# Will this change to a Trainium2 kernel pass its check?

The kernel runs 3 model parts in a row (tinyllama, hgrn, minicpm2) on the 8 cores of one Trainium2 chip. It is written with Tile and Bass and kept as a source tree under src/, which a build step joins into one file. The check builds it, runs it in the instruction-level simulator with the race detector on, and compares the outputs with a reference. The source before the change passes.

## The change

~~~diff
--- a/src/common/stream.py
+++ b/src/common/stream.py
@@ -1,6 +1,6 @@
 from concourse import mybir
 from src.common.ctx import BF16
-RING = 3
+RING = 6
 class Load:
     def __init__(self, name, first, last, pieces, aside=False):
         self.name, self.first, self.last, self.pieces, self.aside = name, first, last, pieces, aside
--- a/src/hgrn/plan.py
+++ b/src/hgrn/plan.py
@@ -10,9 +10,9 @@
     ("z", 256, "gatesA", "mix", 6), ("z_fullA", 2048, "upA", "proj2"), ("z_halfA", 2304, "upA", "proj2"),
     ("z_fullB", 2048, "upA", "proj2"), ("z_halfB", 2304, "upA", "proj2"), ("z_fullT", 384, "upA", "tail"), ("z_halfT", 448, "upA", "tail"),
     ("z_fullD", 1664, "upA", "mix"), ("z_halfD", 1888, "upA", "mix"),
-    ("xn2", 1024, "proj2", "up3", 4), ("xg2", 512, "proj2", "mix", 4), ("xg2_allA", 4096, "upA", "tail"), ("xg2_allB", 4096, "upA", "scores"),
+    ("xn2", 1024, "gatesA", "up3", 4), ("xg2", 512, "gatesA", "mix", 4), ("xg2_allA", 4096, "upA", "tail"), ("xg2_allB", 4096, "upA", "scores"),
     ("xg2_allT", 768, "upA", "tail"), ("xg2_allD", 3328, "qkv3", "proj3"),
-    ("row4", 512, "proj2", "proj3", 4), ("hid2", 1024, "proj2", "up3", 4),
+    ("row4", 512, "gatesB", "proj3", 4), ("hid2", 1024, "gatesB", "up3", 4),
     ("part2", 4096, "tail", "up3", 3), ("part2T", 768, "tail", "up3"),
     ("recv2A", 4096, "upA", "up3"), ("recv2T", 768, "upA", "qkv3"), ("recv2B", 4096, "qkv3", "up3"), ("recv2D", 3328, "qkv3", "up3"),
     ("y1", 1536, "proj2", "fin3"), ("landing", 4096, "qkv3", "fin3"), ("x3", 100, "proj2", "up3"), ("x3_all", 832, "upA", "qkv3"),
@@ -29,7 +29,7 @@
     Load("wg2", "proj", "gatesB", by_ktiles(KT, 640, 2, lambda ins: [(0, ins["hgrn_w_f"]), (256, ins["hgrn_w_u"]), (448, ins["hgrn_w_y"])])),
     Load("wp2", "proj", "mix", rows_192("hgrn_w_o_own")),
     Load("wgu2", "downB", "proj3", _gate_up),
-    Load("wd2", "gatesB", "up3", by_ktiles(4, 1536, 1, lambda ins: [(0, ins["hgrn_w_mdown"])])),
+    Load("wd2", "downB", "up3", by_ktiles(4, 1536, 1, lambda ins: [(0, ins["hgrn_w_mdown"])])),
 ]
 def join_ends(cx):
     for t in cx.stream.arrived["wg2"]:
--- a/src/minicpm2/plan.py
+++ b/src/minicpm2/plan.py
@@ -27,7 +27,7 @@
     return [(t[:], ins["minicpm2_w_down"].rearrange("(k p) n -> p k n", p=120))]
 LOADS = [
     Load("k_past", "downB", "proj2", _past("minicpm2_k_past")),
-    Load("wq3", "gatesB", "qkv3", by_ktiles(KT, 320, 4, lambda ins: [(at, ins["minicpm2_w_" + x]) for at, x in ((0, "q"), (192, "k"), (256, "v"))])),
+    Load("wq3", "tail", "qkv3", by_ktiles(KT, 320, 4, lambda ins: [(at, ins["minicpm2_w_" + x]) for at, x in ((0, "q"), (192, "k"), (256, "v"))])),
     Load("v_past", "tail", "mix", _past("minicpm2_v_past")),
     Load("wp3", "tail", "proj3", rows_192("minicpm2_w_o_own")),
     Load("wgu3", "qkv3", "up3", by_ktiles(KT, 960, 1, lambda ins: [(0, ins["minicpm2_w_gate"]), (480, ins["minicpm2_w_up"])])),
--- a/src/schedule.py
+++ b/src/schedule.py
@@ -14,10 +14,10 @@
 GROUPS = (
     ("mixA", "mixB", "xg1A", "xg1 sums A", "mixC", "xg1B", "xg1 sums B", "xg1C", "xg1 sums C"),
     (
-        "part1A", "y0gA", "y0g sums A", "part1B", "part1C", "y0gB", "y0g sums B", "zA", "y0gC", "y0g sums C", "zB", "zT",
-        "xg2A", "xg2 sums A", "xg2T", "xg2 sums T", "xg2B", "xg2 sums B", "zD", "part2T", "part2A", "x3",
+        "part1A", "y0gA", "y0g sums A", "part1B", "part1C", "y0gB", "y0g sums B", "zA", "y0gC", "y0g sums C", "xg2A",
+        "xg2 sums A", "zB", "zT", "xg2T", "xg2 sums T", "xg2B", "xg2 sums B", "zD", "part2T", "part2A", "x3",
     ),
-    ("y0", "xg2D", "xg2 sums D", "m", "part2B", "x4", "part2D", "y1AB", "y2", "y1C"),
+    ("xg2D", "xg2 sums D", "m", "y0", "x4", "part2B", "part2D", "y2", "y1AB", "y1C"),
 )
 UP, DOWN = (6, 0, 1, 2), (3, 4, 5)
 ORDERED = {getattr(mybir.EngineType, e) for e in ("PE", "Activation", "DVE", "Pool", "SP")}
@@ -35,15 +35,17 @@
         with tc.manual_schedule(engines=ORDERED):
             start(cx)
             tinyllama(cx)
-            minicpm2(cx, *hgrn(cx))
+            minicpm2(cx, hgrn(cx))
             cx.exchange.finish()
 def start(cx):
     consts.warm(cx)
     consts.identity(cx, "ident", BF16)
     consts.identity(cx, "ident32", F32)
     inputs.load(cx)
-    cx.stream.feed("vec_rows", "wo1", "x_own", "own_rows", "bias_o")
-    cx.stream.feed("wgu1", count=5)
+    cx.stream.feed("vec_rows", "wo1")
+    cx.stream.feed("wgu1", count=4)
+    cx.stream.feed("x_own", "own_rows", "bias_o")
+    cx.stream.feed("wgu1", count=3)
     cx.exchange = Exchange(cx, [[(name, EXCHANGES[name]) for name in group] for group in GROUPS])
 def tinyllama(cx):
     consts.build(cx)
@@ -55,7 +57,7 @@
     gates.prepare(cx)
     a, b, c = (project1.run(cx, chunk, n) for n, chunk in enumerate(ALL))
     cx.stream.hold(some(a, 1))
-    cx.stream.feed("wgu1", count=3)
+    cx.stream.feed("wgu1", count=2)
     go(a, woven)
     some(b, 3)
     up, scale = mlp1.up_by_rows(cx, A, (3, 4, 5)), mlp1.row(cx, A)
@@ -64,26 +66,26 @@
     go(b)
     some(up, 6)
     some(scale, 1)
-    some(c, 3)
+    some(up, 3)
     go(scale)
+    scale = mlp1.row(cx, B)
     some(up, 2)
-    go(c)
-    scale = mlp1.row(cx, B)
-    some(up, 3)
     some(scale, 1)
     some(up, 2)
     go(scale, up)
     up, scale = mlp1.up(cx, B, UP), mlp1.row(cx, C)
     some(up, 1)
+    some(c, 3)
+    some(up, 1)
+    go(c, up)
     some(scale, 1)
-    some(up, 1)
-    go(scale, up, mlp1.down(cx, A, DOWN))
+    go(mlp1.down(cx, A, DOWN), scale)
     up, summed = mlp1.up(cx, C, UP), finish1.reduce(cx, A, 3)
     some(up, 2)
     cx.stream.hold(some(up, 1))
     go(summed)
 def hgrn(cx):
-    cx.stream.feed("k_past", "wgu2")
+    cx.stream.feed("k_past", "wgu2", "wd2")
     p2.join_ends(cx)
     go(mlp1.down(cx, B, DOWN), mlp1.down(cx, C, DOWN))
     gated, summed, turning = gates.run(cx, A, (6, 0, 1, 2, 4)), finish1.reduce(cx, B, 5), cache.turn(cx, (3, 5))
@@ -92,56 +94,46 @@
     go(gated, summed)
     some(turning, 2)
     go(scan.run(cx, A, [A]), finish1.reduce(cx, C, 3))
-    some(turning, 8)
-    gated = gates.run(cx, B, (6, 0, 1, 2, 4))
-    cx.stream.hold(some(gated, 1))
-    cx.stream.feed("wd2", "wq3")
-    go(gated)
-    a, b = project2.run(cx, A, A, 3), project2.run(cx, B, B, 4)
-    gated = gates.run(cx, C, (5, 6, 0, 1, 2))
-    some(a, 1)
-    some(gated, 1)
-    go(scan.run(cx, B, [B]), gated)
-    sent = scan.run(cx, C, [TAIL, BODY])
+    some(turning, 5)
+    a = project2.run(cx, A, A, 3)
+    some(a, 2)
+    go(gates.run(cx, B, (6, 0, 1, 2, 4)), a, scan.run(cx, B, [B]), gates.run(cx, C, (5, 6, 0, 1, 2)))
+    up, sent = mlp2.up(cx, A, (3, 4), early=1), scan.run(cx, C, [TAIL, BODY])
+    some(up, 1)
     some(sent, 1)
-    go(a)
+    scale = mlp2.row(cx, A)
+    some(scale, 1)
     qkv3.prepare(cx)
-    go(turning)
-    some(b, 1)
-    go(project2.run(cx, TAIL, C, 6), b, sent)
-    scale, up = mlp2.row(cx, A), mlp2.up(cx, A, (0, 1), early=1)
+    go(turning, scale, project2.run(cx, TAIL, C, 6), project2.run(cx, B, B, 5), up, sent)
+    few, down, scale = mlp2.few(cx, TAIL, (0, 1)), mlp2.down(cx, A, (2, 3, 4)), mlp2.row(cx, B)
+    cx.stream.hold(some(few, 1))
+    cx.stream.feed("wq3", "v_past", "wp3")
+    go(few, down)
     some(scale, 1)
+    go(finish2.reduce(cx, TAIL, TAIL, 5), scale)
+    up = mlp2.up(cx, B, (0, 1))
     some(up, 1)
-    go(scale, up)
-    few, down = mlp2.few(cx, TAIL, (2, 3)), mlp2.down(cx, A, (4, 5, 6))
-    cx.stream.hold(some(few, 1))
-    cx.stream.feed("v_past", "wp3")
-    go(few, down, finish2.reduce(cx, TAIL, TAIL, 2))
-    scale, up, stored = mlp2.row(cx, B, False), mlp2.up(cx, B, (0, 1)), finish1.store(cx, 5)
-    go(scale)
-    some(up, 1)
-    some(stored, 1)
-    return up, stored
-def minicpm2(cx, b, stored):
+    return up
+def minicpm2(cx, b):
     asking, scored, mixed = qkv3.run(cx), scores.run(cx), mix.run(cx)
     cx.stream.hold(some(asking, 1))
     cx.stream.feed("wgu3")
     go(project2.run(cx, BODY, C, 6), asking)
     some(scored, 1)
     cx.stream.feed("wd3")
-    go(b, scored, mixed, stored)
-    scale, d = mlp2.row(cx, BODY, False), mlp2.up(cx, BODY, (4, 5))
-    go(mlp2.down(cx, B, (4, 5, 6)), finish2.reduce(cx, A, A, 1), scale)
-    some(d, 1)
-    go(project3.run(cx), d, mlp2.down(cx, BODY, (4, 5, 6)), finish2.reduce(cx, B, B, 2))
-    raised, stored = mlp3.up(cx), finish2.store(cx, (A, B), 3)
+    go(b, scored, mixed)
+    scale, d, stored = mlp2.row(cx, BODY), mlp2.up(cx, BODY, (4, 5)), finish1.store(cx, 3)
+    go(scale, d)
+    some(stored, 1)
+    go(project3.run(cx), mlp2.down(cx, B, (4, 5, 6)), mlp2.down(cx, BODY, (4, 5, 6)), stored)
+    raised = mlp3.up(cx)
     some(raised, 12)
-    some(stored, 1)
-    go(raised, mlp3.down(cx))
+    go(finish2.reduce(cx, A, A, 1), raised, finish2.reduce(cx, B, B, 2), mlp3.down(cx))
     last = finish3.run(cx)
     some(last, 1)
-    go(finish2.reduce(cx, BODY, BODY, 3), stored)
-    stored = finish2.store(cx, (C,), 2)
-    some(stored, 1)
-    go(last, stored)
+    ab, d = finish2.store(cx, (A, B), 3), finish2.store(cx, (C,), 4)
+    some(ab, 1)
+    go(finish2.reduce(cx, BODY, BODY, 2))
+    some(d, 1)
+    go(last, ab, d)
 
--- a/src/tinyllama/plan.py
+++ b/src/tinyllama/plan.py
@@ -7,7 +7,7 @@
     ("gain32", 64, "in", "attn"), ("wide", 1536, "in", "attn"), ("table", 1536, "in", "attn"), ("wkv", 4096, "in", "attn"),
     ("raw", 768, "in", "attn", 2), ("both", 1536, "in", "attn", 2), ("turned", 2304, "in", "attn"), ("v", 1152, "in", "attn"),
     ("p", 1536, "in", "attn", 4), ("pT", 1536, "in", "attn", 4),
-    ("mixT", 512, "in", "upB", 3), ("mix_all", 4096, "in", "proj", 3),
+    ("mixT", 512, "in", "upB", 3), ("mix_all", 4096, "in", "upB", 3),
     ("xn1", 1024, "proj", "gatesA", 3), ("xg1", 512, "proj", "gatesA", 3),
     ("xg1_allA", 4096, "in", "upA"), ("xg1_allB", 4096, "in", "upB"), ("xg1_allC", 4096, "in", "upC"),
     ("row2", 512, "upA", "upC", 3), ("hid1A", 1536, "upA", "downA"), ("hid1B", 1536, "upB", "downB"), ("hid1C", 1536, "upC", "downB"),
@@ -41,11 +41,11 @@
 LOADS = [
     Load("gain1", "in", "attn", [([128, KT], _gain)]),
     Load("angles", "in", "attn", [([128, 2, TT, 32], _angles)]),
-    Load("x_own", "in", "proj", [([128, TT, 256], _own)]),
+    Load("x_own", "in", "upB", [([128, TT, 256], _own)]),
     Load("x1", "in", "attn", [([128, 2048], _x_piece(tile)) for tile in range(TT)]),
     Load("raw_kv", "in", "attn", [([128, 2, KT, 64], _kv_piece)]),
     Load("wq", "in", "attn", [([128, 4, 256], _p_major("tinyllama_w_q", 4)(k)) for k in range(0, KT, 4)]),
-    Load("wo1", "in", "proj", by_ktiles(KT, 256, 4, lambda ins: [(0, ins["tinyllama_w_o"])])),
+    Load("wo1", "in", "upB", by_ktiles(KT, 256, 4, lambda ins: [(0, ins["tinyllama_w_o"])])),
     Load("wgu1", "in", "upC", by_ktiles(KT, 2 * HIDDEN + 64, 1, lambda ins: [(0, ins["tinyllama_w_gate"]), (HIDDEN + 64, ins["tinyllama_w_up"])])),
     Load("wd1", "proj", "downB", _down + [([128, 1, 2048], _down_last, _pad)]),
 ]
~~~

## Review

The diff doubles RING from 3 to 6 in src/common/stream.py and reorders the feeds in src/schedule.py. This look follows from the first hunk: what does RING count, which semaphores or queues does it size, and how do feed and hold order a load against the tile memory it fills?

~~~text
$ cat -n src/common/stream.py | sed -n '1,75p'
1	from concourse import mybir
2	from src.common.ctx import BF16
3	RING = 3
4	class Load:
5	    def __init__(self, name, first, last, pieces, aside=False):
6	        self.name, self.first, self.last, self.pieces, self.aside = name, first, last, pieces, aside
7	    def buffers(self):
8	        out = []
9	        for i, (shape, *_) in enumerate(self.pieces):
10	            size = 2
11	            for n in shape[1:]:
12	                size *= n
13	            out.append((f"{self.name}.{i}", size, self.first, self.last))
14	        return out
15	class Stream:
16	    def __init__(self, cx, loads):
17	        self.cx, self.turn, self.gate = cx, 0, None
18	        self.loads = {load.name: load for load in loads}
19	        self.arrived = {load.name: [] for load in loads}
20	        self.ring = [cx.tc.alloc_semaphore(f"weights{i}") for i in range(RING)]
21	    def feed(self, *names, count=None):
22	        for name in names:
23	            todo = self.loads[name].pieces[len(self.arrived[name]) :]
24	            for shape, fill, *prepare in todo[:count]:
25	                self._start(name, shape, fill, *prepare)
26	    def hold(self, instruction):
27	        self.gate = instruction
28	    def _start(self, name, shape, fill, prepare=None):
29	        cx, aside = self.cx, self.loads[name].aside
30	        if aside:
31	            semaphore, queue = cx.tc.alloc_semaphore(f"aside {name}{len(self.arrived[name])}"), cx.nc.scalar
32	        else:
33	            semaphore, queue = self.ring[self.turn % RING], cx.nc.sync
34	            self.turn += 1
35	        tile = cx.tile(f"{name}.{len(self.arrived[name])}", shape, BF16)
36	        parts = fill(cx.ins, tile)
37	        if prepare is not None:
38	            prepare(cx.nc, tile)
39	        with cx.tc.tile_critical(name="load", done={(semaphore, 16 * len(parts)): [tile]}):
40	            section = cx.tc.active_crit_inst
41	            for dst, src in parts:
42	                queue.dma_start(out=dst, in_=src).then_inc(semaphore, 16)
43	        if self.gate is not None and not aside:
44	            how = mybir.DependencyInfo(mybir.DependencyClass.Sync, mybir.DependencyReason.DATA)
45	            cx.tc.add_manual_dep(section, self.gate.ins.name, how, reason="weights held for an exchange")
46	            self.gate = None
47	        self.arrived[name].append(tile)
48	    def ktile(self, name, k, *more):
49	        for tile in [tile for load in (name, *more) for tile in self.arrived[load]]:
50	            if k < tile.shape[1]:
51	                return tile[:, k, :]
52	            k -= tile.shape[1]
53	        raise IndexError((name, k))
54	def by_ktiles(count, columns, chunk, parts):
55	    def piece(k, n):
56	        def fill(ins, t):
57	            out = []
58	            for at, src in parts(ins):
59	                src = src.rearrange("(kt p) n -> p kt n", p=128)[:, k : k + n]
60	                out.append((t[:, :, at : at + src.shape[2]], src))
61	            return out
62	        return [128, n, columns], fill
63	    return [piece(k, min(chunk, count - k)) for k in range(0, count, chunk)]
~~~

RING sizes the list of weights semaphores (line 20) and a load not marked aside takes ring[turn % RING] on nc.sync, one marked aside its own semaphore on nc.scalar, both with a tile from cx.tile (lines 30 to 39). From cx.tile in src/common/ctx.py, imported at line 2: how are tile names turned into addresses, and are lifetimes checked when the tile is made?

~~~text
$ cat -n src/common/ctx.py | sed -n '1,80p'
1	from concourse import mybir
2	BF16, F32, I32 = mybir.dt.bfloat16, mybir.dt.float32, mybir.dt.int32
3	ALU, ACT = mybir.AluOpType, mybir.ActivationFunctionType
4	BANK = 2048
5	class Ctx:
6	    def __init__(self, tc, ins, outs, sbuf, psum, places):
7	        self.tc, self.nc, self.ins, self.outs = tc, tc.nc, ins, outs
8	        self.sbuf, self.psum, self.places = sbuf, psum, places
9	        self.live, self.turns = {}, {}
10	        self.pid = self.nc.sync.partition_id()
11	    def tile(self, name, shape, dtype, chunk=""):
12	        place = name + chunk if name + chunk in self.places else name
13	        offset, step, slots = self.places[place]
14	        turn = self.turns.get(place, 0)
15	        self.turns[place] = turn + 1
16	        size = 2 if dtype == BF16 else 4
17	        for n in shape[1:]:
18	            size *= n
19	        assert size <= step, f"{name}: {size} bytes in a buffer of {step}"
20	        t = self.sbuf.tile(list(shape), dtype, offset=offset + (turn % slots) * step, name=f"{name}{turn}")
21	        self.live[name + chunk] = t
22	        return t
23	    def __getitem__(self, name):
24	        return self.live[name]
25	    def bank(self, shape, dtype, ring):
26	        turn = self.turns.get(ring, 0)
27	        self.turns[ring] = turn + 1
28	        return self.psum.tile(list(shape), dtype, offset=ring[turn % len(ring)] * BANK, name=f"bank{ring[turn % len(ring)]}")
~~~

The stream lines gave RING as a semaphore count and did not show the order of the feeds; the hunks of src/schedule.py reorder them. From that diff: which generator stands where in the file before the change, and which helper calls make the order of engines and the exchange groups?

~~~text
$ cat -n src/schedule.py | sed -n '1,80p'
1	from concourse import bass, mybir
2	from src.common import arena, consts, matmul, vectors
3	from src.common.chunks import A, ALL, B, BODY, C, TAIL
4	from src.common.ctx import BF16, F32, Ctx
5	from src.common.exchange import Exchange
6	from src.common.stream import Stream
7	from src.common.weave import run as go, some
8	from src.tinyllama import plan as p1, inputs, qkv as qkv1, attention, project as project1, mlp as mlp1, finish as finish1
9	from src.hgrn import plan as p2, gates, scan, project as project2, mlp as mlp2, finish as finish2
10	from src.minicpm2 import plan as p3, cache, qkv as qkv3, scores, mix, project as project3, mlp as mlp3, finish as finish3
11	LOADS = vectors.LOADS + p1.LOADS + p2.LOADS + p3.LOADS
12	BUFFERS = consts.BUFFERS + p1.BUFFERS + p2.BUFFERS + p3.BUFFERS + [b for load in LOADS for b in load.buffers()]
13	EXCHANGES = p1.EXCHANGES | p2.EXCHANGES | p3.EXCHANGES
14	GROUPS = (
15	    ("mixA", "mixB", "xg1A", "xg1 sums A", "mixC", "xg1B", "xg1 sums B", "xg1C", "xg1 sums C"),
16	    (
17	        "part1A", "y0gA", "y0g sums A", "part1B", "part1C", "y0gB", "y0g sums B", "zA", "y0gC", "y0g sums C", "zB", "zT",
18	        "xg2A", "xg2 sums A", "xg2T", "xg2 sums T", "xg2B", "xg2 sums B", "zD", "part2T", "part2A", "x3",
19	    ),
20	    ("y0", "xg2D", "xg2 sums D", "m", "part2B", "x4", "part2D", "y1AB", "y2", "y1C"),
21	)
22	UP, DOWN = (6, 0, 1, 2), (3, 4, 5)
23	ORDERED = {getattr(mybir.EngineType, e) for e in ("PE", "Activation", "DVE", "Pool", "SP")}
24	def run(tc, ins, outs):
25	    places = arena.solve(BUFFERS)
26	    with tc.tile_pool(name="arena", bufs=1) as sbuf, tc.psum_pool(name="banks", bufs=1) as psum:
27	        cx = Ctx(tc, dict(ins), outs, sbuf, psum, places)
28	        owned = bass.ds((cx.pid % 6) * 256, 256)
29	        for name in ("hgrn_w_o", "minicpm2_w_o"):
30	            cx.ins[name + "_own"] = cx.ins[name][:, owned]
31	        for name in vectors.OWNED:
32	            cx.ins[name + "_own"] = cx.ins[name][owned]
33	        cx.ins["tinyllama_x_own"] = cx.ins["tinyllama_x"][:, bass.ds(cx.pid * 256, 256)]
34	        cx.stream = Stream(cx, LOADS)
35	        with tc.manual_schedule(engines=ORDERED):
36	            start(cx)
37	            tinyllama(cx)
38	            minicpm2(cx, *hgrn(cx))
39	            cx.exchange.finish()
40	def start(cx):
41	    consts.warm(cx)
42	    consts.identity(cx, "ident", BF16)
43	    consts.identity(cx, "ident32", F32)
44	    inputs.load(cx)
45	    cx.stream.feed("vec_rows", "wo1", "x_own", "own_rows", "bias_o")
46	    cx.stream.feed("wgu1", count=5)
47	    cx.exchange = Exchange(cx, [[(name, EXCHANGES[name]) for name in group] for group in GROUPS])
48	def tinyllama(cx):
49	    consts.build(cx)
50	    qkv1.prepare(cx)
51	    matmul.keep_warm(cx, 7168, 4)
52	    woven = attention.run(cx)
53	    some(woven, 1)
54	    vectors.turn(cx)
55	    gates.prepare(cx)
56	    a, b, c = (project1.run(cx, chunk, n) for n, chunk in enumerate(ALL))
57	    cx.stream.hold(some(a, 1))
58	    cx.stream.feed("wgu1", count=3)
59	    go(a, woven)
60	    some(b, 3)
61	    up, scale = mlp1.up_by_rows(cx, A, (3, 4, 5)), mlp1.row(cx, A)
62	    cx.stream.hold(some(up, 1))
63	    cx.stream.feed("wgu1", "wd1", "wg2", "wp2")
64	    go(b)
65	    some(up, 6)
66	    some(scale, 1)
67	    some(c, 3)
68	    go(scale)
69	    some(up, 2)
70	    go(c)
71	    scale = mlp1.row(cx, B)
72	    some(up, 3)
73	    some(scale, 1)
74	    some(up, 2)
75	    go(scale, up)
76	    up, scale = mlp1.up(cx, B, UP), mlp1.row(cx, C)
77	    some(up, 1)
78	    some(scale, 1)
79	    some(up, 1)
80	    go(scale, up, mlp1.down(cx, A, DOWN))
~~~

Ctx.tile places a tile at offset plus step times turn modulo slots (lines 13 to 20), and Ctx.bank takes ring banks in call order (lines 25 to 28). The diff's GROUPS entries reach Exchange at line 47 of src/schedule.py. From there: who increments and awaits each group's semaphores, and does the order within a group decide anything?

~~~text
$ cat -n src/common/exchange.py | sed -n '1,80p'
1	from concourse import mybir
2	from concourse.replica_groups import get_cc_xor_peer_info
3	from src.common.ctx import F32
4	GROUPS = [list(range(8))]
5	ARMS = 256
6	FROM_ALL = "recv3"
7	DRAM = "dram"
8	SLOTS = 64
9	LOOSE = 6
10	ROWS = "R p f -> S p R f"
11	class Exchange:
12	    def __init__(self, cx, groups):
13	        self.cx, self.groups, self.at, self.todo, self.unread = cx, groups, -1, [], {}
14	        self._open_next()
15	    def _open_next(self):
16	        self.at += 1
17	        if self.at == len(self.groups):
18	            return
19	        cx, group = self.cx, self.groups[self.at]
20	        self.todo = [name for name, _ in group]
21	        self._settle()
22	        landing = [self._landing(*tile) for _, tiles in group for tile in tiles]
23	        slots = SLOTS if self.at == 0 else 2 * len(group)
24	        self.opening = cx.tc.collective(replica_groups=GROUPS, shared_outs=landing, sems=slots, stream=f"group{self.at % 2}")
25	        self.cc = self.opening.__enter__()
26	        self.free = list(self.cc.sems)
27	    def _landing(self, buffer, chunk, shape, dtype):
28	        cx = self.cx
29	        if buffer != DRAM:
30	            tile = cx.tile(buffer, shape, dtype, chunk)
31	            if buffer == FROM_ALL:
32	                cx.nc.gpsimd.memset(tile[:], 0.0)
33	            return tile[:]
34	        cx.live[DRAM + chunk] = cx.nc.dram_tensor(f"landing_{chunk}", list(shape), dtype)
35	        return cx[DRAM + chunk][:, :, :]
36	    def _sent(self, name):
37	        assert self.todo.pop(0) == name, name
38	        if not self.todo:
39	            self.opening.__exit__(None, None, None)
40	            self._open_next()
41	    def _settle(self, loose=LOOSE):
42	        for key in list(self.unread)[: max(len(self.unread) - loose, 0)]:
43	            cc, slot, count, sources = self.unread.pop(key)
44	            cc.wait_inc(slot, count, acquire_for_writing=sources, block_collective=True)
45	    def finish(self):
46	        self._settle(0)
47	    def hold(self, instruction):
48	        cx = self.cx
49	        gate = cx.nc.gpsimd.memset(cx.tile("tiny", [1, 1], F32)[:], 0.0)
50	        how = mybir.DependencyInfo(mybir.DependencyClass.Sync, mybir.DependencyReason.DATA)
51	        cx.tc.add_manual_dep(gate.ins, instruction.ins.name, how, reason="one exchange after the other")
52	    def send(self, name, parts, form="repeat"):
53	        assert self.todo[0] == name, (self.todo, name)
54	        self._settle()
55	        cc, arrived, read = self.cc, self.free.pop(), self.free.pop()
56	        total = 0
57	        for dst, src, pattern in parts:
58	            total += cc.remote_dma_broadcast_einops(dst, src, remote_sem=arrived, local_sem=read, **{form: pattern})
59	        cc.wait_inc(arrived, total, acquire=[dst for dst, _, _ in parts])
60	        count = len(parts) * self.cx.nc.gpsimd.remote_dma_broadcast_local_sem_inc
61	        self.unread[name] = (cc, read, count, [src for _, src, _ in parts])
62	        self._sent(name)
63	    def send_192(self, name, full, half, sent_full, sent_half):
64	        self.send(name, [(full, sent_full, ROWS), (half[0:64, 1:9], sent_half, ROWS), (half[64:128, 0:8], sent_half, ROWS)])
65	    def send_words(self, name, dst, src):
66	        self.send(name, [(dst[:].bitcast(F32), src[:].bitcast(F32), ROWS)])
67	    def send_to_rank0(self, name, dst, slot, src):
68	        assert self.todo[0] == name, (self.todo, name)
69	        cx, cc, arrived = self.cx, self.cc, self.free.pop()
70	        for arm in cx.tc.SwitchCoreId([mybir.EngineType.Pool], n=ARMS):
71	            rank = arm.logical % 8
72	            peer = _route(arm, rank, 0)
73	            for to, what in zip(slot(rank), src):
74	                cc.remote_dma(to, what, remote_sem=arrived, pid=peer.peer_pid, routing_id=peer.peer_routing_id, dma_engine_mask=peer.peer_dma_mask)
75	            if rank == 0:
76	                engines = len(src) * sum(bin(_route(arm, r, 0).peer_dma_mask).count("1") for r in range(8))
77	                cc.wait_inc(arrived, engines, acquire=[dst])
78	        self._sent(name)
79	def _route(arm, sender, receiver):
80	    return get_cc_xor_peer_info(arm.logical - arm.logical % 8 + sender, sender ^ receiver, node_id_4=arm.node_id_4)
~~~

The lines of src/schedule.py gave the order up to mlp1.down for A; its printed part did not show the phases named in the plan hunks. The plan hunks of src/hgrn/plan.py change first phases: how does arena.solve, called at line 25 of src/schedule.py, place buffers, and in which phase order?

~~~text
$ cat -n src/common/arena.py | sed -n '1,60p'
1	import random
2	from src.common.timeline import STAGE
3	LIMIT = 207 * 1024
4	ALIGN = 32
5	TRIES = 4000
6	def solve(buffers):
7	    rows = []
8	    for name, size, first, last, *slots in buffers:
9	        step, slots = -(-size // ALIGN) * ALIGN, slots[0] if slots else 1
10	        rows.append((step * slots, name, STAGE[first], STAGE[last], step, slots))
11	    assert len({r[1] for r in rows}) == len(rows), "two buffers share a name"
12	    tops = []
13	    for seed in range(TRIES):
14	        shuffle = random.Random(seed)
15	        weight = {r[1]: r[0] * (r[3] - r[2] + 2) * shuffle.uniform(0.4, 1.0) for r in rows}
16	        places, top = _place(sorted(rows, key=lambda r: (-weight[r[1]], r[1])))
17	        if top <= LIMIT:
18	            return places
19	        tops.append(top)
20	    raise AssertionError(f"no room: {min(tops)}; needed by stage {_needed(rows)}")
21	def _place(rows):
22	    placed, places = [], {}
23	    for total, name, first, last, step, slots in rows:
24	        at = 0
25	        for low, high in sorted((o, o + t) for o, t, f, l in placed if f <= last and first <= l):
26	            if at + total <= low:
27	                break
28	            at = max(at, high)
29	        placed.append((at, total, first, last))
30	        places[name] = (at, step, slots)
31	    return places, max(o + t for o, t, _, _ in placed)
32	def _needed(rows):
33	    return {stage: sum(r[0] for r in rows if r[2] <= n <= r[3]) for stage, n in STAGE.items()}
~~~

Exchange allocates every landing tile of a group when the group opens (line 22), pops slots from the end of its list, and its send first settles the oldest unread sends beyond six; arena.solve shares bytes of buffers with disjoint stages. The diff also gives mlp2.up the ring (3, 4) with early=1 and keeps mlp2.row. From those calls: which banks do up, row, few and down take, and when do they read them?

~~~text
$ cat -n src/hgrn/mlp.py | sed -n '1,75p'
1	from src.common import glu, matmul, norm, pipeline
2	from src.common.ctx import ACT, ALU, BF16, F32
3	from src.hgrn.config import D, KT, OWNERS
4	def row(cx, whole, on_pool=True):
5	    return norm.gathered_row(cx, cx["sums_allxg2" + whole.name][:OWNERS], D, "row4", (7,), whole.name, on_pool)
6	def up(cx, part, ring, early=0):
7	    x, n = cx["xg2_all" + part.name], part.n
8	    hid = cx.tile("hid2", [128, 4, n], BF16, part.name)
9	    ktiles = [(k, x[:, k // 2, (k % 2) * n : (k % 2) * n + n]) for k in range(KT)]
10	    waiting = []
11	    for i in (0, 2):
12	        ps = cx.bank([128, 2, 2, n], F32, ring)
13	        for j in range(2):
14	            for side in range(2):
15	                at = side * 512 + (i + j) * 128
16	                last = matmul.accumulate(cx, [(ps[:, j, side], lambda k, at=at: cx.stream.ktile("wgu2", k)[:, at : at + 128])], ktiles)
17	        waiting.append((i, ps))
18	        if i >= 2 * early:
19	            for j, ps in waiting:
20	                glu.gated(cx, ps[:], cx["row4" + part.name][:], hid[:, j : j + 2, :])
21	            waiting = []
22	        yield last
23	def down(cx, part, ring):
24	    hid, n = cx["hid2" + part.name], part.n
25	    out = cx.tile("part2", [128, 8, 2, n], BF16, part.name)
26	    cx.nc.gpsimd.memset(out[:, OWNERS:], 0.0)
27	    def weights(s, m, k):
28	        at = s * 256 + m * 128
29	        return cx.stream.ktile("wd2", k)[:, at : at + 128]
30	    used = [hid, *cx.stream.arrived["wd2"]]
31	    pipeline.sums(cx, "down2", [128, 2, n], ring, OWNERS, [(k, hid[:, k, :]) for k in range(4)], weights, used, (out, lambda s: out[:, s]))
32	    yield
33	    _send(cx, part, out)
34	    yield
35	def _send(cx, part, out):
36	    recv = cx["recv2" + part.name]
37	    cx.exchange.send("part2" + part.name, [(recv[:], out[:].rearrange("p s m t -> p s (m t)"), "R p S f -> S p R f")], form="rearrange")
38	def few(cx, part, banks):
39	    nc, x, n, scale = cx.nc, cx["xg2_all" + part.name], part.n, row(cx, part)
40	    hid = cx.tile("hid2", [128, 4, n], BF16, part.name)
41	    ktiles = [(k, x[:, k // 2, (k % 2) * n : (k % 2) * n + n]) for k in range(KT)]
42	    ps = cx.bank([128, 2, 4, n], F32, (banks[0],))
43	    for tile in range(8):
44	        side, i = tile // 4, tile % 4
45	        if tile in (1, 7):
46	            next(scale)
47	        at = side * 512 + i * 128
48	        last = matmul.accumulate(cx, [(ps[:, side, i], lambda k: cx.stream.ktile("wgu2", k)[:, at : at + 128])], ktiles)
49	    by = cx["row4" + part.name][:].unsqueeze(1).to_broadcast([128, 8, n])
50	    pre, side = cx.tile("pre", [128, 2, 4, n], F32), cx.tile("side", [128, 4, n], BF16)
51	    nc.vector.tensor_tensor(out=pre[:].rearrange("p s i t -> p (s i) t"), in0=ps[:].rearrange("p s i t -> p (s i) t"), in1=by, op=ALU.mult)
52	    nc.scalar.activation(out=side[:], in_=pre[:, 0], func=ACT.Silu)
53	    nc.vector.tensor_tensor(out=hid[:], in0=side[:], in1=pre[:, 1], op=ALU.mult)
54	    yield last
55	    out = cx.tile("part2", [128, 8, 2, n], BF16, part.name)
56	    nc.gpsimd.memset(out[:, OWNERS:], 0.0)
57	    ps = cx.bank([128, OWNERS, 2, n], F32, (banks[1],))
58	    for s in range(OWNERS):
59	        for m in range(2):
60	            at = s * 256 + m * 128
61	            matmul.accumulate(cx, [(ps[:, s, m], lambda k: cx.stream.ktile("wd2", k)[:, at : at + 128])], [(k, hid[:, k, :]) for k in range(4)])
62	    nc.vector.tensor_copy(out[:, :OWNERS], ps[:])
63	    _send(cx, part, out)
64	    yield
~~~

The arena lines showed that stages come from STAGE, and Ctx.bank showed that rings are only tuples of bank numbers. The diff weaves mlp2.up over (3, 4), cache.turn over (3, 5), scan.run, finish and project calls. Which files call cx.bank with which ring, how does the weave helper advance generators, and where do yields stand?

~~~text
$ grep -rnE 'cx\.bank\(|yield|^def |STAGE|\.bank\(' src/common
src/common/transpose.py:2:def to_bank(cx, ps, blocks, at=0):
src/common/norm.py:4:def scale_columns(cx, sums, dim):
src/common/norm.py:9:def inverse_root(cx, sums, dim):
src/common/norm.py:15:def rsqrt(cx, x):
src/common/norm.py:28:def row_broadcast(cx, scale, name, ring, chunk="", by=1.0):
src/common/norm.py:30:    ps = cx.bank([128, n], F32, ring)
src/common/norm.py:35:def gathered_row(cx, sums, dim, name, ring, chunk, on_pool=True):
src/common/norm.py:37:    ps = cx.bank([tokens, 1], F32, ring)
src/common/norm.py:46:    yield
src/common/norm.py:48:    yield
src/common/norm.py:49:def square_sums(cx, squares, out, ring):
src/common/norm.py:51:    ps = cx.bank([tokens, 1], F32, ring)
src/common/norm.py:55:def total(cx, parts):
src/common/arena.py:2:from src.common.timeline import STAGE
src/common/arena.py:6:def solve(buffers):
src/common/arena.py:10:        rows.append((step * slots, name, STAGE[first], STAGE[last], step, slots))
src/common/arena.py:21:def _place(rows):
src/common/arena.py:32:def _needed(rows):
src/common/arena.py:33:    return {stage: sum(r[0] for r in rows if r[2] <= n <= r[3]) for stage, n in STAGE.items()}
src/common/stream.py:54:def by_ktiles(count, columns, chunk, parts):
src/common/weave.py:1:def run(*stages):
src/common/weave.py:5:def some(stage, units):
src/common/consts.py:24:def _diagonal(nc, t, value, base, columns):
src/common/consts.py:26:def identity(cx, name, dtype):
src/common/consts.py:30:def warm(cx):
src/common/consts.py:32:def build(cx):
src/common/vectors.py:8:def _rows(ins, t):
src/common/vectors.py:18:def _own_rows(ins, t):
src/common/vectors.py:20:def _clear(nc, t):
src/common/vectors.py:27:def turn(cx):
src/common/vectors.py:28:    nc, ps = cx.nc, cx.bank([128, COUNT], BF16, (7,))
src/common/vectors.py:34:def columns(cx, name, count):
src/common/vectors.py:36:def column(cx, name, n=0):
src/common/chunks.py:5:def within(part, whole):
src/common/matmul.py:2:def accumulate(cx, targets, ktiles, first=True, last=True):
src/common/matmul.py:9:def keep_warm(cx, columns, bank):
src/common/matmul.py:10:    ps = cx.bank([128, 512], F32, (bank,))
src/common/exchange.py:79:def _route(arm, sender, receiver):
src/common/glu.py:2:def silu_scaled(cx, ps, scale, out):
src/common/glu.py:7:def gated(cx, ps, scale, out):
(59 lines in all)
~~~

The ring (3, 5) of cache.turn is unchanged in the diff, but the number of turning steps taken before hgrn's next generators falls from 8 to 5 while mlp2.up now takes (3, 4). From that hunk and the import at line 10 of src/schedule.py: which banks does cache.turn hold across its yields, and what does it write?

~~~text
$ cat -n src/minicpm2/cache.py | sed -n '1,60p'
1	from src.common import transpose
2	from src.common.ctx import BF16
3	from src.minicpm2.config import BLOCKS, PAIRS
4	from src.minicpm2.plan import past
5	def turn(cx, ring):
6	    nc = cx.nc
7	    kT = cx.tile("kT3", [128, PAIRS, 642], BF16)
8	    for j in range(PAIRS):
9	        ps = cx.bank([128, BLOCKS * 128], BF16, ring)
10	        for two in range(2):
11	            blocks = [(k * 128, past(cx, "k_past", 2 * j + two, k)) for k in range(BLOCKS)]
12	            transpose.to_bank(cx, ps, blocks, at=two * 64)
13	        (nc.scalar.copy if j % 2 else nc.vector.tensor_copy)(kT[:, j, 0:640], ps[:])
14	        yield
~~~

cache.turn takes one bank per step of PAIRS steps (lines 8 and 9), and mlp2.up with early=1 leaves its first bank unread until i is 2 (lines 18 to 21); the last grep named src/common/weave.py. Over all of src: what is PAIRS, how many turning steps run where, which calls share the tuples (3, 5) and (3, 4), and how does weave run stages?

~~~text
$ grep -rnE 'turning|PAIRS.*=|\(3, [45]\)|stage\b|stages\b|next\(|islice' src
src/minicpm2/config.py:4:KT, OWNERS, PAIRS, BLOCKS = 12, 6, 12, 5
src/schedule.py:89:    gated, summed, turning = gates.run(cx, A, (6, 0, 1, 2, 4)), finish1.reduce(cx, B, 5), cache.turn(cx, (3, 5))
src/schedule.py:93:    some(turning, 2)
src/schedule.py:95:    some(turning, 8)
src/schedule.py:109:    go(turning)
src/common/arena.py:20:    raise AssertionError(f"no room: {min(tops)}; needed by stage {_needed(rows)}")
src/common/arena.py:33:    return {stage: sum(r[0] for r in rows if r[2] <= n <= r[3]) for stage, n in STAGE.items()}
src/common/weave.py:1:def run(*stages):
src/common/weave.py:2:    for stage in stages:
src/common/weave.py:3:        for _ in stage:
src/common/weave.py:5:def some(stage, units):
src/common/weave.py:8:        out = next(stage, None)
src/common/exchange.py:14:        self._open_next()
src/common/exchange.py:15:    def _open_next(self):
src/common/exchange.py:40:            self._open_next()
src/tinyllama/inputs.py:30:    cx.live["turning"] = []
src/tinyllama/inputs.py:35:        cx["turning"].append(ps)
src/tinyllama/inputs.py:42:    for g, ps in zip(range(0, KT, 4), cx["turning"]):
src/tinyllama/attention.py:7:PAIRS = HEADS // 2
src/hgrn/gates.py:17:            next(scale)
src/hgrn/gates.py:19:            next(scale)
src/hgrn/mlp.py:46:            next(scale)
~~~

The grep showed PAIRS 12, turning as a stage in src/schedule.py (in src/tinyllama/inputs.py the name keys a list of banks), and weave.run finishing each stage in turn; it showed no tuple literal (3, 4) before the change and (3, 5) just for cache.turn. The diff runs turning while the first bank of mlp2.up is unread. In docs: what happens when a tile is taken at an offset whose earlier tile still has readers ahead?

~~~text
$ grep -rnE '([Rr]elease|deadlock|[Oo]verlap|slot).*(tile|wait|read|offset|order|use)' docs
(library or docs, not printed)
~~~

The docs grep pointed to line 48 of 02-tile.md in the programming-models folder: tiles at hand-given offsets may overlap, Tile adds the waits, and the printed part stops before the rule for a late reader. In lines 40 to 64: does an access to the older tile after the newer tile's write wait in a cycle, or read stale bytes?

~~~text
$ cat -n docs/trainium-docs/programming-models/02-tile.md | sed -n '40,64p'
(library or docs, not printed)
~~~

For tiles placed by offset=, line 48 of that page has a first write wait for the last use of tiles written before it on the same bytes; line 62 names a compile deadlock, that of a single instruction whose input tile and output tile are different tiles with the same bytes. What remains is whether mlp2.up starts on bank 3: over all of src, can any slice or other ring advance the count of (3, 4), and which bank calls touch banks 3 to 5?

~~~text
$ grep -rnE 'bank\(|ring\[|banks\[|UP\[|DOWN\[|cx\.turns|self\.turns' src
src/minicpm2/mix.py:7:    ps = cx.bank([128, BLOCKS, ROWS], BF16, (0,))
src/minicpm2/mix.py:9:        transpose.to_bank(cx, ps[:, k, :], [(0, p[:, k * 128 : k * 128 + 128])])
src/minicpm2/mix.py:12:    new = cx.bank([SEQS, ROWS], BF16, (1,))
src/minicpm2/mix.py:13:    transpose.to_bank(cx, new, [(0, spread[:])])
src/minicpm2/mix.py:18:    out = cx.bank([128, 6, 64], F32, (6,))
src/minicpm2/mix.py:32:    ps = cx.bank([64, 6, 128], BF16, (0,))
src/minicpm2/mix.py:34:        transpose.to_bank(cx, ps[:, q, :], [(0, m4[:, q, :])])
src/minicpm2/mlp.py:8:    gate, lift = (cx.bank([SEQS, HIDDEN], F32, (n,)) for n in (4, 5))
src/minicpm2/mlp.py:16:    ps = cx.bank([120, 4, SEQS], BF16, (6,))
src/minicpm2/mlp.py:18:        transpose.to_bank(cx, ps[:, k, :], [(0, hid[:, k * 120 : k * 120 + 120])])
src/minicpm2/mlp.py:23:    ps = cx.bank([128, 384], F32, (0,))
src/minicpm2/project.py:8:    banks = [cx.bank([128, SEQS], F32, (1 + m,)) for m in range(2)]
src/minicpm2/project.py:9:    targets = [(banks[m][:], lambda k, m=m: cx.stream.ktile("wp3", k)[:, m * 128 : m * 128 + 128]) for m in range(2)]
src/minicpm2/project.py:16:        nc.vector.scalar_tensor_tensor(out=xn[:, m, :], in0=banks[m][:], scalar=DEPTH, in1=y[:, m, TAIL.lo : TAIL.lo + TAIL.n], op0=ALU.mult, op1=ALU.add)
src/minicpm2/finish.py:9:    ps = cx.bank([128, 384], F32, (1,))
src/minicpm2/cache.py:9:        ps = cx.bank([128, BLOCKS * 128], BF16, ring)
src/minicpm2/cache.py:12:            transpose.to_bank(cx, ps, blocks, at=two * 64)
src/minicpm2/scores.py:6:    ps = cx.bank([ROWS, 1024], F32, (2,))
src/minicpm2/qkv.py:27:    ps = cx.bank([SEQS, 320], F32, (0,))
src/minicpm2/qkv.py:49:    ps = cx.bank([64, 4, SEQS], BF16, (1,))
src/minicpm2/qkv.py:51:        transpose.to_bank(cx, ps[:, n, :], [(0, turned[:, n].rearrange("t s e -> t (s e)"))])
src/common/transpose.py:2:def to_bank(cx, ps, blocks, at=0):
src/common/norm.py:30:    ps = cx.bank([128, n], F32, ring)
src/common/norm.py:37:    ps = cx.bank([tokens, 1], F32, ring)
src/common/norm.py:51:    ps = cx.bank([tokens, 1], F32, ring)
src/common/ctx.py:9:        self.live, self.turns = {}, {}
src/common/ctx.py:14:        turn = self.turns.get(place, 0)
src/common/ctx.py:15:        self.turns[place] = turn + 1
src/common/ctx.py:25:    def bank(self, shape, dtype, ring):
src/common/ctx.py:26:        turn = self.turns.get(ring, 0)
src/common/ctx.py:27:        self.turns[ring] = turn + 1
src/common/ctx.py:28:        return self.psum.tile(list(shape), dtype, offset=ring[turn % len(ring)] * BANK, name=f"bank{ring[turn % len(ring)]}")
src/common/stream.py:33:            semaphore, queue = self.ring[self.turn % RING], cx.nc.sync
src/common/vectors.py:28:    nc, ps = cx.nc, cx.bank([128, COUNT], BF16, (7,))
src/common/matmul.py:10:    ps = cx.bank([128, 512], F32, (bank,))
src/common/pipeline.py:4:    banks = [cx.bank(shape, F32, (b,)) for b in ring[: min(len(ring), units)]]
src/common/pipeline.py:12:            bank = banks[u % len(banks)]
src/common/residual.py:7:    ps = cx.bank([128, n], F32, ring)
src/common/residual.py:22:    ps = cx.bank([1, n], F32, (7,))
src/common/residual.py:32:        ps = cx.bank([128, 256], BF16, ring)
(61 lines in all)
~~~

The printed 40 of 61 lines show no other ring that advances the tuple (3, 4); the rest stayed unseen, among them those of hgrn and tinyllama, so a start on bank 3 is very likely. The open question for the check is whether the first bank of mlp2.up blocks the remaining turning steps, as the wait rule for overlapping tiles implies.

## Verdict

1. The diff starts mlp2.up for A on ring (3, 4) with early=1, takes one step, and later runs go(turning, scale, ..., up, sent). Before, turning had ended (src/schedule.py line 109) before mlp2.up was built, on (0, 1).
2. In src/hgrn/mlp.py lines 11 to 22, early=1 leaves the first bank unread until i is 2, in the second step. src/common/ctx.py lines 25 to 28 give that bank as 3 if (3, 4) has count 0; the tuple grep over src/ shows no earlier (3, 4).
3. src/common/weave.py lines 1 to 3 finish each stage in turn. PAIRS is 12 and 2 + 5 turning steps are done, so 5 remain, and they use both banks of (3, 5). src/minicpm2/cache.py lines 8 to 13 thus write bank 3 before up's second step.
4. A first write waits for the last use of earlier tiles on those bytes (Tile page line 48). That use is glu.gated, issued after turning, under manual_schedule with PE, Activation and DVE ordered: a cycle.
5. RING 6 widens the semaphore list (src/common/stream.py lines 20 and 33); no harm was seen, but the semaphore total was not counted.
6. Open: arena room for longer lifetimes, the later project1 for C, and the exchange reorder against its senders. The bank cycle weighs most.

Forecast: deadlock.

## The check

~~~text
tile_stack_tinyllama_hgrn_minicpm2.py: 42 modules, 1564 lines
E   concourse.bass_interp.DeadlockException: Deadlock detected!
E   Tile bank3_2991 (needed by I-2992, InstMatmult from src/common/transpose.py:6) is waiting for a slot of tag 'offset=6144 bytes=2048 bufs=1 align_bytes=32' of pool 'banks' (bufs=1); all of that tag's slots are held by bank3_2894.
E   If the tiles on a line above must be live at the same time, raise bufs= for their tag or give some of them another tag.
E   If tiles on the same bytes must be live at the same time, give one of them other bytes, for example with offset= or a larger ring window.
Core 0 deadlocked waiting for tile slot bank3_2991 (space=PSUM, bytes=262144, tag=Some("offset=6144 bytes=2048 bufs=1 align_bytes=32_banks_98")) in I-2992
(cores stuck: [0]; every core's waits and its program are in check.log)
1 failed
~~~

## Finding the cause

The output names bank3_2991, wanted by a transpose in src/common/transpose.py line 6, held by bank3_2894. Whether the holder is the first bank of mlp2.up was not shown. In check.log: which instructions wrote and read bank3_2894, and what waits on its release?

~~~text
$ grep -rnE 'bank3_2894|bank3_2991|bank4_2|hgrn/mlp.py:(16|20)|Circular|cycle' check.log
17778:Core 0 deadlocked waiting for tile slot bank3_2991 (space=PSUM, bytes=262144, tag=Some("offset=6144 bytes=2048 bufs=1 align_bytes=32_banks_98")) in instruction I-2992
20211:I-2084:  PE Matmult no_sync_deps=[I-2081] out=[sym_ap(bank4_2066)] in=[sym_ap(hid10_1274), sym_ap(wd1.00_965)] start_tensor_calc=True stop_tensor_calc=False tile_size=(128, 128) tile_position=(0, 0)  layer=timed_kernel
20212:I-2085:  PE Matmult no_sync_deps=[I-2084] out=[sym_ap(bank4_2066)] in=[sym_ap(hid10_1274), sym_ap(wd1.10_970)] start_tensor_calc=False stop_tensor_calc=False tile_size=(128, 128) tile_position=(0, 0)  layer=timed_kernel
20213:I-2086:  PE Matmult no_sync_deps=[I-2085] out=[sym_ap(bank4_2066)] in=[sym_ap(hid10_1274), sym_ap(wd1.20_975)] start_tensor_calc=False stop_tensor_calc=False tile_size=(128, 128) tile_position=(0, 0)  layer=timed_kernel
20214:I-2087:  PE Matmult no_sync_deps=[I-2086] out=[sym_ap(bank4_2066)] in=[sym_ap(hid10_1274), sym_ap(wd1.30_980)] start_tensor_calc=False stop_tensor_calc=False tile_size=(128, 128) tile_position=(0, 0)  layer=timed_kernel
20215:I-2088:  PE Matmult no_sync_deps=[I-2087] out=[sym_ap(bank4_2066)] in=[sym_ap(hid10_1274), sym_ap(wd1.40_985)] start_tensor_calc=False stop_tensor_calc=False tile_size=(128, 128) tile_position=(0, 0)  layer=timed_kernel
20216:I-2089:  PE Matmult no_sync_deps=[I-2088] out=[sym_ap(bank4_2066)] in=[sym_ap(hid10_1274), sym_ap(wd1.50_990)] start_tensor_calc=False stop_tensor_calc=True tile_size=(128, 128) tile_position=(0, 0)  layer=timed_kernel
20217:I-2090:  PE Matmult no_sync_deps=[I-2089] out=[sym_ap(bank4_2066)] in=[sym_ap(hid10_1274), sym_ap(wd1.00_965)] start_tensor_calc=True stop_tensor_calc=False tile_size=(128, 128) tile_position=(0, 0)  layer=timed_kernel
20218:I-2091:  PE Matmult no_sync_deps=[I-2090] out=[sym_ap(bank4_2066)] in=[sym_ap(hid10_1274), sym_ap(wd1.10_970)] start_tensor_calc=False stop_tensor_calc=False tile_size=(128, 128) tile_position=(0, 0)  layer=timed_kernel
20219:I-2092:  PE Matmult no_sync_deps=[I-2091] out=[sym_ap(bank4_2066)] in=[sym_ap(hid10_1274), sym_ap(wd1.20_975)] start_tensor_calc=False stop_tensor_calc=False tile_size=(128, 128) tile_position=(0, 0)  layer=timed_kernel
20220:I-2093:  PE Matmult no_sync_deps=[I-2092] out=[sym_ap(bank4_2066)] in=[sym_ap(hid10_1274), sym_ap(wd1.30_980)] start_tensor_calc=False stop_tensor_calc=False tile_size=(128, 128) tile_position=(0, 0)  layer=timed_kernel
20221:I-2094:  PE Matmult no_sync_deps=[I-2093] out=[sym_ap(bank4_2066)] in=[sym_ap(hid10_1274), sym_ap(wd1.40_985)] start_tensor_calc=False stop_tensor_calc=False tile_size=(128, 128) tile_position=(0, 0)  layer=timed_kernel
20222:I-2095:  PE Matmult no_sync_deps=[I-2094] out=[sym_ap(bank4_2066)] in=[sym_ap(hid10_1274), sym_ap(wd1.50_990)] start_tensor_calc=False stop_tensor_calc=True tile_size=(128, 128) tile_position=(0, 0)  update:S[down1_filled]++1 layer=timed_kernel
[cut]
~~~

The change is now in src/schedule.py, and the transposing stage and mlp2.up meet in hgrn. From the output's bank 3 and the hunk at hgrn: in which exact order do the steps stand between some(up, 1) and the last step of up, and which generators use banks there?

~~~text
$ cat -n src/schedule.py | sed -n '86,140p'
86	    go(summed)
87	def hgrn(cx):
88	    cx.stream.feed("k_past", "wgu2", "wd2")
89	    p2.join_ends(cx)
90	    go(mlp1.down(cx, B, DOWN), mlp1.down(cx, C, DOWN))
91	    gated, summed, turning = gates.run(cx, A, (6, 0, 1, 2, 4)), finish1.reduce(cx, B, 5), cache.turn(cx, (3, 5))
92	    some(gated, 2)
93	    some(summed, 1)
94	    go(gated, summed)
95	    some(turning, 2)
96	    go(scan.run(cx, A, [A]), finish1.reduce(cx, C, 3))
97	    some(turning, 5)
98	    a = project2.run(cx, A, A, 3)
99	    some(a, 2)
100	    go(gates.run(cx, B, (6, 0, 1, 2, 4)), a, scan.run(cx, B, [B]), gates.run(cx, C, (5, 6, 0, 1, 2)))
101	    up, sent = mlp2.up(cx, A, (3, 4), early=1), scan.run(cx, C, [TAIL, BODY])
102	    some(up, 1)
103	    some(sent, 1)
104	    scale = mlp2.row(cx, A)
105	    some(scale, 1)
106	    qkv3.prepare(cx)
107	    go(turning, scale, project2.run(cx, TAIL, C, 6), project2.run(cx, B, B, 5), up, sent)
108	    few, down, scale = mlp2.few(cx, TAIL, (0, 1)), mlp2.down(cx, A, (2, 3, 4)), mlp2.row(cx, B)
109	    cx.stream.hold(some(few, 1))
110	    cx.stream.feed("wq3", "v_past", "wp3")
111	    go(few, down)
112	    some(scale, 1)
113	    go(finish2.reduce(cx, TAIL, TAIL, 5), scale)
114	    up = mlp2.up(cx, B, (0, 1))
115	    some(up, 1)
116	    return up
117	def minicpm2(cx, b):
118	    asking, scored, mixed = qkv3.run(cx), scores.run(cx), mix.run(cx)
119	    cx.stream.hold(some(asking, 1))
120	    cx.stream.feed("wgu3")
121	    go(project2.run(cx, BODY, C, 6), asking)
122	    some(scored, 1)
123	    cx.stream.feed("wd3")
124	    go(b, scored, mixed)
125	    scale, d, stored = mlp2.row(cx, BODY), mlp2.up(cx, BODY, (4, 5)), finish1.store(cx, 3)
126	    go(scale, d)
127	    some(stored, 1)
128	    go(project3.run(cx), mlp2.down(cx, B, (4, 5, 6)), mlp2.down(cx, BODY, (4, 5, 6)), stored)
129	    raised = mlp3.up(cx)
130	    some(raised, 12)
131	    go(finish2.reduce(cx, A, A, 1), raised, finish2.reduce(cx, B, B, 2), mlp3.down(cx))
132	    last = finish3.run(cx)
133	    some(last, 1)
134	    ab, d = finish2.store(cx, (A, B), 3), finish2.store(cx, (C,), 4)
135	    some(ab, 1)
136	    go(finish2.reduce(cx, BODY, BODY, 2))
137	    some(d, 1)
138	    go(last, ab, d)
~~~

The output names only banks 3 tiles, so one possible cure is a bank that nothing else takes while mlp2.up waits. From the stages of go in hgrn: which banks do scan, project2, residual, norm and the other hgrn stages take, by the ring passed to them?

~~~text
$ grep -rnE 'bank\(|sums\(cx|ring|banks|row_broadcast|square_sums|gathered_row|yield|residual\.' src/hgrn
src/hgrn/gates.py:8:def run(cx, chunk, banks):
src/hgrn/gates.py:12:    scale = norm.gathered_row(cx, cx["sums_ally0g" + chunk.name][:OWNERS], D, "row3", (7,), chunk.name, on_pool=False)
src/hgrn/gates.py:13:    for (name, at), bank in zip(COLUMNS.items(), banks):
src/hgrn/gates.py:14:        ps[name] = cx.bank([128, n], F32, (bank,))
src/hgrn/gates.py:23:        yield last
src/hgrn/mlp.py:5:    return norm.gathered_row(cx, cx["sums_allxg2" + whole.name][:OWNERS], D, "row4", (7,), whole.name, on_pool)
src/hgrn/mlp.py:6:def up(cx, part, ring, early=0):
src/hgrn/mlp.py:12:        ps = cx.bank([128, 2, 2, n], F32, ring)
src/hgrn/mlp.py:22:        yield last
src/hgrn/mlp.py:23:def down(cx, part, ring):
src/hgrn/mlp.py:31:    pipeline.sums(cx, "down2", [128, 2, n], ring, OWNERS, [(k, hid[:, k, :]) for k in range(4)], weights, used, (out, lambda s: out[:, s]))
src/hgrn/mlp.py:32:    yield
src/hgrn/mlp.py:34:    yield
src/hgrn/mlp.py:38:def few(cx, part, banks):
src/hgrn/mlp.py:42:    ps = cx.bank([128, 2, 4, n], F32, (banks[0],))
src/hgrn/mlp.py:54:    yield last
src/hgrn/mlp.py:57:    ps = cx.bank([128, OWNERS, 2, n], F32, (banks[1],))
src/hgrn/mlp.py:64:    yield
src/hgrn/project.py:8:    ps = cx.bank([128, 2, n], F32, (bank,))
src/hgrn/project.py:14:    yield last
src/hgrn/project.py:15:    residual.gather(cx, chunk, kept(cx, chunk, ps, "hgrn_g_m", "xg2", "xn2"), "xg2")
src/hgrn/project.py:16:    yield
src/hgrn/project.py:17:    residual.send_sums(cx, chunk, "xg2")
src/hgrn/project.py:18:    yield
src/hgrn/finish.py:8:    residual.reduce_received(cx, cx["recv2" + part.name], old, y[:, :, part.lo : part.lo + part.n], (bank,))
src/hgrn/finish.py:11:    yield
src/hgrn/finish.py:17:    norm.square_sums(cx, sq[:], x3[0:24, 48:50].bitcast(F32), (7,))
src/hgrn/finish.py:22:    yield from residual.store(cx, "y1" + "".join(chunk.name for chunk in chunks), cols, cx.outs[1][lo : lo + 128 * len(cols)], OWNERS, (bank,))
src/hgrn/scan.py:19:        yield
~~~

The hgrn lines put turning, project2 on 6 and 5 and the rows on 7 between the two steps of mlp2.up, and show scan with no bank call; the printed matches in check.log are for bank3_2991 and bank4_2066, none for bank3_2894. In check.log: which instructions touch bank3_2894 itself, and on which operands?

~~~text
$ grep -rnE bank3_2894 check.log
24172:E   Tile bank3_2991 (needed by I-2992, InstMatmult from src/common/transpose.py:6) is waiting for a slot of tag 'offset=6144 bytes=2048 bufs=1 align_bytes=32' of pool 'banks' (bufs=1); all of that tag's slots are held by bank3_2894.
~~~

The hgrn listing names residual.gather, kept and send_sums in project2 but not their banks. A cure that puts the first bank of mlp2.up on 4 needs bank 4 free until go ends it. In src/common and through project2: which ring do residual, gathered rows and square sums take?

~~~text
$ grep -rnE 'residual\.[a-z_]+\(|square_sums\(|row_broadcast\(|kept\(|def prepare|cx\.bank\(\[1, n\]|, \([0-9], ?[0-9]?\)|\(ring|ring\)' src
src/minicpm2/mix.py:7:    ps = cx.bank([128, BLOCKS, ROWS], BF16, (0,))
src/minicpm2/mix.py:12:    new = cx.bank([SEQS, ROWS], BF16, (1,))
src/minicpm2/mix.py:18:    out = cx.bank([128, 6, 64], F32, (6,))
src/minicpm2/mix.py:32:    ps = cx.bank([64, 6, 128], BF16, (0,))
src/minicpm2/mlp.py:16:    ps = cx.bank([120, 4, SEQS], BF16, (6,))
src/minicpm2/mlp.py:23:    ps = cx.bank([128, 384], F32, (0,))
src/minicpm2/project.py:19:    norm.square_sums(cx, sq[:], x4[0:SEQS, 48:50].bitcast(F32), (3,))
src/minicpm2/finish.py:9:    ps = cx.bank([128, 384], F32, (1,))
src/minicpm2/cache.py:5:def turn(cx, ring):
src/minicpm2/cache.py:9:        ps = cx.bank([128, BLOCKS * 128], BF16, ring)
src/minicpm2/scores.py:6:    ps = cx.bank([ROWS, 1024], F32, (2,))
src/minicpm2/qkv.py:4:def prepare(cx):
src/minicpm2/qkv.py:27:    ps = cx.bank([SEQS, 320], F32, (0,))
src/minicpm2/qkv.py:49:    ps = cx.bank([64, 4, SEQS], BF16, (1,))
src/schedule.py:91:    gated, summed, turning = gates.run(cx, A, (6, 0, 1, 2, 4)), finish1.reduce(cx, B, 5), cache.turn(cx, (3, 5))
src/schedule.py:101:    up, sent = mlp2.up(cx, A, (3, 4), early=1), scan.run(cx, C, [TAIL, BODY])
src/schedule.py:108:    few, down, scale = mlp2.few(cx, TAIL, (0, 1)), mlp2.down(cx, A, (2, 3, 4)), mlp2.row(cx, B)
src/schedule.py:114:    up = mlp2.up(cx, B, (0, 1))
src/schedule.py:125:    scale, d, stored = mlp2.row(cx, BODY), mlp2.up(cx, BODY, (4, 5)), finish1.store(cx, 3)
src/common/norm.py:28:def row_broadcast(cx, scale, name, ring, chunk="", by=1.0):
src/common/norm.py:30:    ps = cx.bank([128, n], F32, ring)
src/common/norm.py:37:    ps = cx.bank([tokens, 1], F32, ring)
src/common/norm.py:47:    row_broadcast(cx, scale, name, ring, chunk, by)
src/common/norm.py:49:def square_sums(cx, squares, out, ring):
src/common/norm.py:51:    ps = cx.bank([tokens, 1], F32, ring)
src/common/ctx.py:25:    def bank(self, shape, dtype, ring):
src/common/ctx.py:26:        turn = self.turns.get(ring, 0)
src/common/ctx.py:28:        return self.psum.tile(list(shape), dtype, offset=ring[turn % len(ring)] * BANK, name=f"bank{ring[turn % len(ring)]}")
src/common/vectors.py:28:    nc, ps = cx.nc, cx.bank([128, COUNT], BF16, (7,))
src/common/pipeline.py:4:    banks = [cx.bank(shape, F32, (b,)) for b in ring[: min(len(ring), units)]]
src/common/residual.py:5:def reduce_received(cx, received, residual, out, ring):
src/common/residual.py:7:    ps = cx.bank([128, n], F32, ring)
src/common/residual.py:22:    ps = cx.bank([1, n], F32, (7,))
src/common/residual.py:28:def store(cx, name, cols, out, owners, ring):
src/common/residual.py:32:        ps = cx.bank([128, 256], BF16, ring)
src/tinyllama/inputs.py:10:    nc, ps = cx.nc, cx.bank([128, 2 * TT, 128], BF16, (5,))
src/tinyllama/mlp.py:9:    return norm.gathered_row(cx, cx["sums_allxg1" + chunk.name][:], D, "row2", (7,), chunk.name)
src/tinyllama/mlp.py:20:def up_by_rows(cx, chunk, ring):
src/tinyllama/mlp.py:35:def up(cx, chunk, ring):
src/tinyllama/mlp.py:40:        ps = cx.bank([128, 2, 2, n], F32, ring)
(61 lines in all)
~~~

The printed lines show bank 7 for residual line 22 and for the gathered rows of src/hgrn/mlp.py line 5, and no bank 4 user but mlp2.up itself inside that go. The holder's operands remain unseen: bank3_2894 appears just in the message. In check.log: what are the instructions numbered near the holder and near I-2992?

~~~text
$ grep -rnE '(^|\[35m)I-(2894|2895|2896|2942|2943|2989|2991):' check.log
(nothing)
~~~

The ring grep printed calls but not how project2 keeps its bank between its steps. From the call project2.run(cx, A, A, 3) at line 98 of src/schedule.py: is its bank 3 read before the second step ends, so that it cannot be the holder or block mlp2.up?

~~~text
$ cat -n src/hgrn/project.py | sed -n '1,40p'
1	from src.common import matmul, residual
2	from src.common.chunks import within
3	from src.common.ctx import F32
4	from src.tinyllama.project import kept
5	def run(cx, chunk, whole, bank):
6	    nc, n = cx.nc, chunk.n
7	    y = cx["y0" + whole.name][:, :, within(chunk, whole)]
8	    ps = cx.bank([128, 2, n], F32, (bank,))
9	    nc.tensor.matmul(ps[:], lhsT=cx["ident"][:], rhs=y, start=True, stop=False)
10	    for m in range(2):
11	        nc.tensor.matmul(ps[:, m], lhsT=cx.stream.arrived["bias_o"][0][:, m * 128 : m * 128 + 128], rhs=cx["ones_row"][:, :n], start=False, stop=False)
12	    targets = [(ps[:, m], lambda k, m=m: cx.stream.ktile("wp2", k)[:, m * 128 : m * 128 + 128]) for m in range(2)]
13	    last = matmul.accumulate(cx, targets, ktiles(cx["z_full" + chunk.name], cx["z_half" + chunk.name]), first=False)
14	    yield last
15	    residual.gather(cx, chunk, kept(cx, chunk, ps, "hgrn_g_m", "xg2", "xn2"), "xg2")
16	    yield
17	    residual.send_sums(cx, chunk, "xg2")
18	    yield
19	def ktiles(full, half):
20	    return [(k, full[:, k, :]) for k in range(8)] + [(8 + j, half[:, 2 * j + 1, :]) for j in range(4)]
~~~

Lines 8 to 16 of src/hgrn/project.py show bank 3 of project2 for A passed to kept in the second step, so some(a, 2) issues it before mlp2.up starts; that bank is not the holder. The open question is whether swapping the two banks of mlp2.up for A clears the scheduler's wait and whether the rest of the change then passes.

The scheduler reports bank3_2991, wanted by a transpose of src/common/transpose.py line 6, waiting for bank3_2894. The holder is most likely the first bank of mlp2.up for A: at src/schedule.py line 101 the ring (3, 4) gives bank 3 first, and early=1 leaves it unread until the second step (src/hgrn/mlp.py lines 11 to 22). Between the two steps, go at line 107 runs turning to its end first. With 2 + 5 of 12 steps done, the next steps, counted from 0, are 7 on bank 5 and 8 on bank 3. Step 8 waits for glu.gated, which stands in the second step of up, behind turning on the ordered engines. The ring (3, 4) together with moving turning behind some(up, 1) sets it off.

~~~diff
--- a/src/schedule.py
+++ b/src/schedule.py
@@ -98,7 +98,7 @@
     a = project2.run(cx, A, A, 3)
     some(a, 2)
     go(gates.run(cx, B, (6, 0, 1, 2, 4)), a, scan.run(cx, B, [B]), gates.run(cx, C, (5, 6, 0, 1, 2)))
-    up, sent = mlp2.up(cx, A, (3, 4), early=1), scan.run(cx, C, [TAIL, BODY])
+    up, sent = mlp2.up(cx, A, (4, 3), early=1), scan.run(cx, C, [TAIL, BODY])
     some(up, 1)
     some(sent, 1)
     scale = mlp2.row(cx, A)
~~~

The build should get past bank 3: mlp2.up holds bank 4, which no printed stage of that go takes, and reaches bank 3 after turning has ended. The check will likely pass, though arena lifetimes and exchange order in the change were not all followed.

~~~text
tile_stack_tinyllama_hgrn_minicpm2.py: 42 modules, 1564 lines
E   concourse.bass_interp.DeadlockException: Deadlock detected!
E   Tile p30_3803 (needed by I-3807, InstActivation from src/common/softmax.py:14) is waiting for a slot of tag 'offset=172448 bytes=1312 bufs=1 align_bytes=32' of pool 'arena' (bufs=1); live tiles on the bytes of that tag's free slots: y00_1900, y01_2368, y02_2507.
E   If tiles on the same bytes must be live at the same time, give one of them other bytes, for example with offset= or a larger ring window.
Core 0 deadlocked waiting for tile slot p30_3803 (space=SB, bytes=167936, tag=Some("offset=172448 bytes=1312 bufs=1 align_bytes=32_arena_95")) in I-3807
(cores stuck: [0]; every core's waits and its program are in check.log)
1 failed
~~~

The swap cleared bank 3; the build now stops at p30_3803 on bytes where y00, y01 and y02 still live. The diff moves finish1.store behind go(b, scored, mixed). Over src: which stages are declared for y0 and p3, which lines use y0, and in what order do the stages run?

~~~text
$ grep -rnE '"y0"|"p3"|"y0" \+|"y1"|STAGE|"up3"|"scores"|x4_all|"m_all"' src
src/minicpm2/mix.py:6:    nc, p, new_v = cx.nc, cx["p3"], cx["new_v"]
src/minicpm2/mlp.py:7:    h, scale = gained(cx, cx["x4_all"], "minicpm2_g_m", "h4")
src/minicpm2/project.py:7:    nc, y = cx.nc, cx["y1"]
src/minicpm2/project.py:20:    cx.exchange.send_words("x4", cx["x4_all"], x4)
src/minicpm2/plan.py:6:    ("kT3", PAIRS * 642 * 2, "gatesA", "scores"),
src/minicpm2/plan.py:9:    ("qz", 1880, "proj2", "scores"), ("own3", 48, "proj2", "mix"), ("spread3", 48, "mix", "mix"),
src/minicpm2/plan.py:10:    ("p3", 1284, "scores", "mix"), ("pT3", 720, "mix", "mix"), ("p_new", 144, "proj2", "mix"),
src/minicpm2/plan.py:13:    ("xn3", 192, "proj3", "proj3"), ("sq3", 96, "proj3", "proj3"), ("x4", 100, "proj2", "fin3"), ("x4_all", 832, "qkv3", "fin3"),
src/minicpm2/plan.py:14:    ("h4", KT * 24 * 2, "up3", "up3"), ("side3", 960, "up3", "up3"), ("hid3", 960, "up3", "up3"), ("hidT3", 192, "up3", "up3"),
src/minicpm2/plan.py:15:    ("part3", 768, "up3", "fin3"), ("y2", 768, "fin3", "fin3"), ("recv3", 6144, "qkv3", "fin3"),
src/minicpm2/plan.py:33:    Load("wgu3", "qkv3", "up3", by_ktiles(KT, 960, 1, lambda ins: [(0, ins["minicpm2_w_gate"]), (480, ins["minicpm2_w_up"])])),
src/minicpm2/plan.py:34:    Load("wd3", "scores", "up3", [([120, 4, 1536], _down)]),
src/minicpm2/plan.py:38:    "x4": [("x4_all", "", [128, 8, 50], BF16)],
src/minicpm2/finish.py:4:    nc, x = cx.nc, cx["x4_all"]
src/minicpm2/scores.py:10:    p = cx.tile("p3", [ROWS, 642], BF16)
src/schedule.py:20:    ("xg2D", "xg2 sums D", "m", "y0", "x4", "part2B", "part2D", "y2", "y1AB", "y1C"),
src/common/arena.py:2:from src.common.timeline import STAGE
src/common/arena.py:10:        rows.append((step * slots, name, STAGE[first], STAGE[last], step, slots))
src/common/arena.py:33:    return {stage: sum(r[0] for r in rows if r[2] <= n <= r[3]) for stage, n in STAGE.items()}
src/common/timeline.py:10:    "qkv3", "scores", "mix", "proj3",
src/common/timeline.py:11:    "up3", "fin3",
src/common/timeline.py:13:STAGE = {name: n for n, name in enumerate(NAMES)}
src/tinyllama/plan.py:15:    ("y0", 512, "upC", "qkv3", 3), ("y0g", 512, "upC", "tail", 3),
src/tinyllama/plan.py:66:EXCHANGES["y0"] = [("dram", "y0", [8, 128, 768], BF16)]
src/tinyllama/finish.py:6:    y = cx.tile("y0", [128, 2, n], BF16, chunk.name)
src/tinyllama/finish.py:15:    yield from residual.store(cx, "y0", [cx["y0" + chunk.name] for chunk in ALL], cx.outs[0], 8, (bank,))
src/hgrn/gates.py:4:COLUMNS = {"f0": 0, "u0": 256, "f1u1": 128, "y0": 448, "y1": 512}
src/hgrn/gates.py:25:    glu.silu_scaled(cx, ps["y0"][:], row[:], sides[0][:])
src/hgrn/gates.py:26:    glu.silu_scaled(cx, ps["y1"][64:128], row[64:128], sides[1][:])
src/hgrn/project.py:7:    y = cx["y0" + whole.name][:, :, within(chunk, whole)]
src/hgrn/plan.py:13:    ("xn2", 1024, "gatesA", "up3", 4), ("xg2", 512, "gatesA", "mix", 4), ("xg2_allA", 4096, "upA", "tail"), ("xg2_allB", 4096, "upA", "scores"),
src/hgrn/plan.py:15:    ("row4", 512, "gatesB", "proj3", 4), ("hid2", 1024, "gatesB", "up3", 4),
src/hgrn/plan.py:16:    ("part2", 4096, "tail", "up3", 3), ("part2T", 768, "tail", "up3"),
src/hgrn/plan.py:17:    ("recv2A", 4096, "upA", "up3"), ("recv2T", 768, "upA", "qkv3"), ("recv2B", 4096, "qkv3", "up3"), ("recv2D", 3328, "qkv3", "up3"),
src/hgrn/plan.py:18:    ("y1", 1536, "proj2", "fin3"), ("landing", 4096, "qkv3", "fin3"), ("x3", 100, "proj2", "up3"), ("x3_all", 832, "upA", "qkv3"),
src/hgrn/plan.py:32:    Load("wd2", "downB", "up3", by_ktiles(4, 1536, 1, lambda ins: [(0, ins["hgrn_w_mdown"])])),
src/hgrn/finish.py:6:    y = cx.live.get("y1") or cx.tile("y1", [128, 2, 384], BF16)
src/hgrn/finish.py:20:    y, lo = cx["y1"], chunks[0].lo
src/hgrn/finish.py:22:    yield from residual.store(cx, "y1" + "".join(chunk.name for chunk in chunks), cols, cx.outs[1][lo : lo + 128 * len(cols)], OWNERS, (bank,))
~~~

The same deadlock text names y00 to y02 as live; finish1.store in the diff is their likely last reader. From the import of finish as finish1 at line 8 of src/schedule.py: what do store and reduce read from y0, and which scratch tiles does store take?

~~~text
$ cat -n src/tinyllama/finish.py | sed -n '1,40p'
1	from src.common import residual
2	from src.common.chunks import ALL
3	from src.common.ctx import ACT, BF16
4	def reduce(cx, chunk, bank):
5	    nc, n = cx.nc, chunk.n
6	    y = cx.tile("y0", [128, 2, n], BF16, chunk.name)
7	    residual.reduce_received(cx, cx["recv1" + chunk.name], cx["xn1" + chunk.name][:], y[:], (bank,))
8	    residual.gather(cx, chunk, residual.with_gain(cx, chunk, y[:], "hgrn_g_a", "y0g"), "y0g")
9	    sq = cx.tile("sq", [128, 2, n], BF16, "y0g" + chunk.name)
10	    nc.scalar.activation(out=sq[:], in_=y[:], func=ACT.Square)
11	    yield
12	    residual.send_sums(cx, chunk, "y0g")
13	    yield
14	def store(cx, bank):
15	    yield from residual.store(cx, "y0", [cx["y0" + chunk.name] for chunk in ALL], cx.outs[0], 8, (bank,))
~~~

y0 ends at qkv3 in src/tinyllama/plan.py line 15 while p3 starts at scores, and finish1.store, now behind go(b, scored, mixed), hands y0 to residual.store. From that call: in which step does store read y0, and which staging tiles does it take, so that the stage y0 must reach is known?

~~~text
$ cat -n src/common/residual.py | sed -n '1,55p'
1	from concourse import mybir
2	from src.common import vectors
3	from src.common.ctx import ACT, ALU, BF16, F32
4	from src.common.exchange import DRAM, ROWS
5	def reduce_received(cx, received, residual, out, ring):
6	    nc, n = cx.nc, received.shape[2]
7	    ps = cx.bank([128, n], F32, ring)
8	    for r in range(8):
9	        nc.tensor.matmul(ps[:], lhsT=cx["ident"][:], rhs=received[:, r, :], start=r == 0, stop=r == 7)
10	    nc.vector.tensor_tensor(out=out, in0=ps[:].rearrange("p (m t) -> p m t", m=2), in1=residual, op=ALU.add)
11	def with_gain(cx, chunk, x, gain, name):
12	    n = chunk.n
13	    sent = cx.tile(name, [128, 2, n], BF16)
14	    g = vectors.columns(cx, gain, 2).unsqueeze(2).to_broadcast([128, 2, n])
15	    cx.nc.vector.tensor_tensor(out=sent[:], in0=x, in1=g, op=ALU.mult)
16	    return sent
17	def gather(cx, chunk, sent, name):
18	    every = cx[name + "_all" + chunk.name]
19	    cx.exchange.send(name + chunk.name, [(every[:], sent[:].rearrange("p m t -> p (m t)"), ROWS)])
20	def send_sums(cx, chunk, name):
21	    nc, n, sq = cx.nc, chunk.n, cx["sq" + name + chunk.name]
22	    ps = cx.bank([1, n], F32, (7,))
23	    for m in range(2):
24	        nc.tensor.matmul(ps[:], lhsT=cx["ones"][:], rhs=sq[:, m, :], start=m == 0, stop=m == 1)
25	    sums = cx.tile("sums", [1, n], F32)
26	    nc.vector.tensor_copy(sums[:], ps[:])
27	    cx.exchange.send(f"{name} sums {chunk.name}", [(cx["sums_all" + name + chunk.name][:], sums[:], "R p f -> S (R p) f")])
28	def store(cx, name, cols, out, owners, ring):
29	    nc, groups = cx.nc, len(cols)
30	    own = cx.tile("y_own", [128, groups, 256], BF16)
31	    for g, part in enumerate(cols):
32	        ps = cx.bank([128, 256], BF16, ring)
33	        for m in range(2):
34	            nc.tensor.transpose(ps[:, m * 128 : m * 128 + 128], part[:, m], cx["ident"][:])
35	        nc.scalar.copy(own[:, g, :], ps[:])
36	    sent = own[:].rearrange("p g c -> p (g c)")
37	    if DRAM + name in cx.live:
38	        every = cx[DRAM + name]
39	        cx.exchange.send_to_rank0(name, every[:, :, :], lambda r: [every[r]], [sent])
40	        out = out.rearrange("(g p) (r c) -> g r p c", p=128, r=owners)
41	        src = [every[:owners, :, g * 256 : g * 256 + 256] for g in range(groups)]
42	    else:
43	        every = cx["landing" + name]
44	        cx.exchange.send_to_rank0(name, every[:], lambda r: [every[:, r]], [sent])
45	        out = out.rearrange("(g p) (r c) -> g p r c", p=128, r=owners)
46	        src = [every[:, :owners, g * 256 : g * 256 + 256] for g in range(groups)]
47	    yield
48	    for arm in cx.tc.SwitchCoreId([mybir.EngineType.SP], n=128):
49	        if arm.logical % 8 == 0:
50	            for g in range(groups):
51	                nc.sync.dma_start(out=out[g], in_=src[g])
52	    yield
~~~

The stage of y0 stands at line 15 of src/tinyllama/plan.py, printed above. Further names there may also be read in the delayed store or reached late by the delayed project1 for C. From that file: which other buffers of lines 5 to 25 end near the moved readers, and which does residual.store stage into?

~~~text
$ cat -n src/tinyllama/plan.py | sed -n '1,68p'
1	from src.common.chunks import ALL
2	from src.common.ctx import BF16, F32
3	from src.common.stream import Load, by_ktiles
4	from src.tinyllama.config import HIDDEN, KT, TT
5	BUFFERS = [
6	    ("junk", 4096, "in", "attn"), ("h1", 12288, "in", "attn"),
7	    ("gain32", 64, "in", "attn"), ("wide", 1536, "in", "attn"), ("table", 1536, "in", "attn"), ("wkv", 4096, "in", "attn"),
8	    ("raw", 768, "in", "attn", 2), ("both", 1536, "in", "attn", 2), ("turned", 2304, "in", "attn"), ("v", 1152, "in", "attn"),
9	    ("p", 1536, "in", "attn", 4), ("pT", 1536, "in", "attn", 4),
10	    ("mixT", 512, "in", "upB", 3), ("mix_all", 4096, "in", "upB", 3),
11	    ("xn1", 1024, "proj", "gatesA", 3), ("xg1", 512, "proj", "gatesA", 3),
12	    ("xg1_allA", 4096, "in", "upA"), ("xg1_allB", 4096, "in", "upB"), ("xg1_allC", 4096, "in", "upC"),
13	    ("row2", 512, "upA", "upC", 3), ("hid1A", 1536, "upA", "downA"), ("hid1B", 1536, "upB", "downB"), ("hid1C", 1536, "upC", "downB"),
14	    ("part1", 4096, "downA", "gatesB", 3), ("recv1A", 4096, "upA", "upC"), ("recv1B", 4096, "upA", "gatesA"), ("recv1C", 4096, "upA", "gatesA"),
15	    ("y0", 512, "upC", "qkv3", 3), ("y0g", 512, "upC", "tail", 3),
16	    ("y0g_allA", 4096, "upA", "gatesA"), ("y0g_allB", 4096, "upA", "gatesB"), ("y0g_allC", 4096, "upA", "gatesB"),
17	]
18	def _p_major(name, chunk):
19	    def piece(k):
20	        def fill(ins, t):
21	            return [(t[:], ins[name].rearrange("(p kt) n -> p kt n", kt=KT)[:, k : k + chunk])]
22	        return fill
23	    return piece
24	def _kv_piece(ins, t):
25	    return [(t[:, i], ins["tinyllama_w_" + x].rearrange("(p kt) n -> p kt n", kt=KT)) for i, x in enumerate("kv")]
26	def _down_last(ins, t):
27	    return [(t[0:64, 0], ins["tinyllama_w_down"][640:704])]
28	def _pad(nc, t):
29	    nc.vector.memset(t[64:128, 0], 0.0)
30	_down = by_ktiles(5, 2048, 1, lambda ins: [(0, ins["tinyllama_w_down"][0:640])])
31	def _x_piece(tile):
32	    def fill(ins, t):
33	        return [(t[:], ins["tinyllama_x"][tile * 128 : tile * 128 + 128])]
34	    return fill
35	def _gain(ins, t):
36	    return [(t[:], ins["tinyllama_g_a"].rearrange("(p kt) -> p kt", kt=KT))]
37	def _angles(ins, t):
38	    return [(t[:, i], ins["tinyllama_" + x].rearrange("(t p) e -> p t e", p=128)) for i, x in enumerate(("cos", "sin"))]
39	def _own(ins, t):
40	    return [(t[:], ins["tinyllama_x_own"].rearrange("(t p) d -> p t d", p=128))]
41	LOADS = [
42	    Load("gain1", "in", "attn", [([128, KT], _gain)]),
43	    Load("angles", "in", "attn", [([128, 2, TT, 32], _angles)]),
44	    Load("x_own", "in", "upB", [([128, TT, 256], _own)]),
45	    Load("x1", "in", "attn", [([128, 2048], _x_piece(tile)) for tile in range(TT)]),
46	    Load("raw_kv", "in", "attn", [([128, 2, KT, 64], _kv_piece)]),
47	    Load("wq", "in", "attn", [([128, 4, 256], _p_major("tinyllama_w_q", 4)(k)) for k in range(0, KT, 4)]),
48	    Load("wo1", "in", "upB", by_ktiles(KT, 256, 4, lambda ins: [(0, ins["tinyllama_w_o"])])),
49	    Load("wgu1", "in", "upC", by_ktiles(KT, 2 * HIDDEN + 64, 1, lambda ins: [(0, ins["tinyllama_w_gate"]), (HIDDEN + 64, ins["tinyllama_w_up"])])),
50	    Load("wd1", "proj", "downB", _down + [([128, 1, 2048], _down_last, _pad)]),
51	]
52	def join_end(cx, k):
53	    t = cx.stream.arrived["wgu1"][k]
54	    cx.nc.scalar.copy(t[:, :, HIDDEN : HIDDEN + 64], t[:, :, 2 * HIDDEN :])
55	def _third(c):
56	    every = [128, 8, 2 * c.n]
57	    return {
58	        "mix": [("mix_all", c.name, every, BF16)],
59	        "xg1": [("xg1_all", c.name, every, BF16)],
60	        "xg1 sums ": [("sums_all", "xg1" + c.name, [8, c.n], F32)],
61	        "part1": [("recv1", c.name, every, BF16)],
62	        "y0g": [("y0g_all", c.name, every, BF16)],
63	        "y0g sums ": [("sums_all", "y0g" + c.name, [8, c.n], F32)],
64	    }
65	EXCHANGES = {name + c.name: tiles for c in ALL for name, tiles in _third(c).items()}
66	EXCHANGES["y0"] = [("dram", "y0", [8, 128, 768], BF16)]
~~~

The lines show that residual.store transposes y0 before its first yield (lines 31 to 35) and that y0 is planned until qkv3. The step runs behind mixed and ahead of project3.run, so proj3 covers it. The open question is whether the arena still has room for y0 that long and whether another buffer is also short.

The scheduler reports p30_3803, written at src/common/softmax.py line 14, waiting for bytes held by y00, y01 and y02. src/tinyllama/plan.py line 15 ends y0 at qkv3, and src/minicpm2/plan.py line 10 starts p3 at scores, so arena.solve gave both the same bytes. The change to src/schedule.py creates finish1.store at line 125 and takes its first step at line 127, behind go(b, scored, mixed) at line 124. That step reads y0 (src/common/residual.py lines 31 to 35). On the ordered engines the p3 write comes before this read and yet waits for it, which is a cycle. Before, finish1.store took its first step in hgrn. Moving it without lengthening y0 sets it off.

~~~diff
--- a/src/tinyllama/plan.py
+++ b/src/tinyllama/plan.py
@@ -12,7 +12,7 @@
     ("xg1_allA", 4096, "in", "upA"), ("xg1_allB", 4096, "in", "upB"), ("xg1_allC", 4096, "in", "upC"),
     ("row2", 512, "upA", "upC", 3), ("hid1A", 1536, "upA", "downA"), ("hid1B", 1536, "upB", "downB"), ("hid1C", 1536, "upC", "downB"),
     ("part1", 4096, "downA", "gatesB", 3), ("recv1A", 4096, "upA", "upC"), ("recv1B", 4096, "upA", "gatesA"), ("recv1C", 4096, "upA", "gatesA"),
-    ("y0", 512, "upC", "qkv3", 3), ("y0g", 512, "upC", "tail", 3),
+    ("y0", 512, "upC", "proj3", 3), ("y0g", 512, "upC", "tail", 3),
     ("y0g_allA", 4096, "upA", "gatesA"), ("y0g_allB", 4096, "upA", "gatesB"), ("y0g_allC", 4096, "upA", "gatesB"),
 ]
 def _p_major(name, chunk):
~~~

With y0 planned until proj3, p3 gets other bytes and the build should get past it. The check will likely pass; the remaining risk is an arena without room for 1536 bytes (3 slots of 512) over three more stages, or another buffer with too short a life.

~~~text
tile_stack_tinyllama_hgrn_minicpm2.py: 42 modules, 1564 lines
Relative error of output 0 in the simulator: 5.338e-03
Relative error of output 1 in the simulator: 7.062e-03
Relative error of output 2 in the simulator: 7.231e-03
1 passed
~~~

The fix was run again with one part left out at a time (lines of the changed kernel):
- src/schedule.py:101: needed; without it: E   concourse.bass_interp.DeadlockException: Deadlock detected!
- src/tinyllama/plan.py:15: needed; without it: E   concourse.bass_interp.DeadlockException: Deadlock detected!

## Why

By line 48 of 02-tile.md, the first write to a tile placed with offset= waits for the last use of tiles written before on those bytes. At src/schedule.py line 101, mlp2.up on (3, 4) with early=1 left bank 3 unread until its second step, while turning at line 107 was to write it first. That bank3_2894 is this bank is likely, not printed; ring (4, 3) cleared the message. Then p30_3803 waited for y00, y01 and y02, planned until qkv3 but read later by finish1.store. Ending y0 at proj3 passed; leaving out either edit deadlocked.

The first try slipped by swapping the banks alone: y0's planned end still preceded its moved read.

In these runs the build deadlocked where a tile's first write stood ahead of a read still due of an older tile on its bytes, and held where that read came first or the bytes differed.

Read before the verdict: src/common/stream.py:1-75, src/common/ctx.py:1-80, src/schedule.py:1-80, src/common/exchange.py:1-80, src/common/arena.py:1-60, src/hgrn/mlp.py:1-75, src/minicpm2/cache.py:1-60, docs/trainium-docs/programming-models/02-tile.md:40-64.
